# Will this change to a Trainium2 kernel pass its check?

The kernel runs 3 model parts in a row (pe, gru, lumina) on the 8 cores of one Trainium2 chip. It is written with Tile and Bass and kept as a source tree under src/, which a build step joins into one file. The check builds it, runs it in the instruction-level simulator with the race detector on, and compares the outputs with a reference. The source before the change passes.

## The change

~~~diff
--- a/src/common/banks.py
+++ b/src/common/banks.py
@@ -10,7 +10,7 @@
     ("max_first", (1, 2, 3, 4), "att", "att", ("max",)),
     ("score", (3, 4, 5), "att", "att", ("max_first",)),
     ("out", (6, 7), "att", "att", ()),
-    ("mod", (5,), "att", "att", ("score",)),
+    ("mod", (5, 7), "att", "att", ("score", "out")),
     ("own", (1, 2), "att", "att", ("max", "max_first")),
     ("wo0", (0,), "att", "att", ("max",)),
     ("norm0", (1, 2), "att", "att", ("max", "max_first", "own")),
--- a/src/lumina/mod.py
+++ b/src/lumina/mod.py
@@ -1,7 +1,8 @@
 from src.common import banks, vectors
 from src.common.names import ACT, P
 from src.lumina.config import GAIN_A, GAIN_M, KC, SHIFT_A, SHIFT_M
-BANK = banks.of("mod")
+BANKS = banks.of("mod")
+THIRD = 384
 def vector(k, which, c=0, count=1):
     at = KC * which + c
     return k.sb.l_mod[:, :, :].rearrange("p r j -> p (r j)")[:, at : at + count]
@@ -14,21 +15,27 @@
     k.pool.chain(nc.gpsimd.tensor_mul(sb.l_c0[:, :], sb.l_th[:, :], cond))
     k.pool.chain(nc.gpsimd.tensor_add(sb.l_c0[:, :], sb.l_c0[:, :], cond))
     return k.pool.mark(nc.gpsimd.tensor_scalar_mul(sb.l_silu[:, :], sb.l_c0[:, :], 0.5))
-def chunk(k, j, silu):
-    nc, sb = k.nc, k.sb
+def rows(k, silu, part):
+    nc, sb, n = k.nc, k.sb, THIRD
     k.pe.after(k.pool, silu)
     for i in range(3):
         k.stream.wait(k.pe, f"l_mod{i}")
+    ps = sb.bank(BANKS[part % 2])[:, 0:n]
     for c in range(KC):
-        inst = nc.tensor.matmul(sb.bank(BANK)[:, j : j + 1], lhsT=sb.l_w_mod[:, c, j * P : (j + 1) * P], rhs=sb.l_silu[:, c : c + 1], start=(c == 0), stop=(c == KC - 1))
-    return inst
-def columns(k, silu, blocks):
-    for j in blocks:
-        inst = chunk(k, j, silu)
+        j, lhs = c % 4, sb.l_silu[:, c : c + 1].broadcast_to([P, 32])
+        rhs = sb.l_w_mod[:, c, part * n : (part + 1) * n]
+        inst = nc.tensor.matmul(ps[32 * j : 32 * j + 32], lhsT=lhs, rhs=rhs, start=c < 4, stop=c >= KC - 4, skip_group_check=True)
+    k.act.after(k.pe, k.pe.mark(inst))
+    return k.act.mark(nc.scalar.copy(sb.l_mrow[:, part * n : (part + 1) * n], ps))
+def columns(k, mark):
+    nc, sb = k.nc, k.sb
+    k.pe.after(k.act, mark)
+    for j in range(9):
+        inst = nc.tensor.matmul(sb.bank(BANKS[1])[:, j : j + 1], lhsT=sb.l_mrow[:, j * P : (j + 1) * P], rhs=sb.k_32th[:, :], start=True, stop=True)
     return k.pe.mark(inst)
 def keep(k, mark):
     k.dve.after(k.pe, mark)
-    return k.dve.mark(k.nc.vector.tensor_add(k.sb.l_modown[:, :], k.sb.bank(BANK)[:, 0:9], vectors.col(k, "lumina_b_mod", 0, 9)))
+    return k.dve.mark(k.nc.vector.tensor_add(k.sb.l_modown[:, :], k.sb.bank(BANKS[1])[:, 0:9], vectors.col(k, "lumina_b_mod", 0, 9)))
 def send(k, read, past):
     for line, m in (*past, (k.dve, read)):
         k.pool.after(line, m)
--- a/src/lumina/plan.py
+++ b/src/lumina/plan.py
@@ -11,6 +11,7 @@
     ("l_w_up", W0 + 59904, (P, 12, 512), BF, "gru", "l_ff"),
     ("l_w_down", W0 + 72192, (P, 4, 1536), BF, "gru", "l_down"),
     ("l_silu", 3264, (P, 12), BF, "start", "wo"),
+    ("l_mrow", A0 + 52736, (P, 1152), BF, "att", "att"),
     ("l_modown", 3296, (P, 9), F32, "start", "gru"),
     ("l_mod", 3360, (P, 8, 9), F32, "start", "end"),
     ("l_g1", 3648, (P, 12), F32, "start", "end"),
--- a/src/pe/first.py
+++ b/src/pe/first.py
@@ -1,5 +1,4 @@
 from src.common import banks, rope, vectors
-from src.common.warm import warm
 from src.lumina import mod
 from src.pe import attention, norm, project
 from src.pe.config import CHUNKS, TILES, by_block
@@ -28,18 +27,19 @@
     def turn(self, t):
         norm.turn(self.k, self.n, t, banks.of("tile"), project.BANK_SPARE, IDLE.get(t, 0))
     def bias(self):
-        project.fold_bias(self.k, self.fold, self.loads.qkv, self.loads.early)
+        for load in (self.loads.qkv, self.loads.early):
+            load.done(self.k.pe)
+        project.fold_bias(self.k, self.fold)
+    def columns(self):
+        project.fold_columns(self.k, self.fold)
     def gain(self):
-        project.fold_gain(self.k, self.fold, self.loads.early)
-    def more_gain(self):
-        project.fold_more(self.k, self.fold)
+        project.fold_gain(self.k, self.fold, self.loads.qkv, self.loads.early)
     def ready(self, i):
-        self.k.pe.after(self.k.act, self.fold.bias)
         self.k.pe.after(self.k.act, self.n.copied[min(4 * i + 3, TILES - 1)])
         for pair in self.fold.scaled:
             self.k.pe.after(*pair)
     def product(self, i, which):
-        project.product(self.k, self.p, i, CHUNKS[i], which)
+        project.product(self.k, self.p, i, CHUNKS[i], which, self.fold)
     def value_product(self, i, *tiles):
         self.marks[i] = project.value_product(self.k, self.p, i, CHUNKS[i], tiles)
     def values(self, i):
@@ -74,17 +74,16 @@
     f.stats(3)
     f.scale(2)
     f.turn(2)
+    f.scale(3)
+    f.turn(3)
+    f.gain()
+    f.bias()
     f.stats(4)
-    f.bias()
-    f.scale(3)
-    f.gain()
-    f.turn(3)
-    f.more_gain()
     f.spread(0, 0, 1, 2, 3)
+    f.columns()
     f.stats(5)
     f.scale(4)
     f.stats(6)
-    warm(k, project.BANK_SPARE, 6)
     f.ready(0)
     f.product(0, 1)
     f.turn(4)
--- a/src/pe/layer.py
+++ b/src/pe/layer.py
@@ -39,7 +39,7 @@
         k.pool.after(k.dve, projected.turns[2, 0].raw)
         k.sp.after(k.pool, k.pool.mark(nc.gpsimd.memset(sb.pe_xo[:, 1], 0.0)))
         load.own_rows(k, loads.own)
-        k.stream.each(down, 3, 2)
+        k.stream.each(down, 3, 2, [(k.pe, k.mod)])
     projected.late[2] = load_behind_projections
     def after_maxes():
         own.append(output.Own(k, loads.own, s.wide.read[s.wide.count - 1]))
@@ -47,15 +47,17 @@
         own.append(t)
         products = [lambda m=m: t.products(range(m, m + 2), free) for m in range(0, 8, 2)]
         return [*own[0].calls(), *products, lambda: t.residual(own[0].mark)]
-    def columns(*blocks):
-        k.mod = mod.columns(k, projected.silu, blocks)
-    for i in range(5):
-        projected.beside[i] = lambda i=i: columns(*range(2 * i, min(2 * i + 2, 9)))
-    projected.beside[5] = lambda: read.append(mod.keep(k, k.mod))
+    def columns():
+        k.mod = mod.columns(k, rows[-1])
+        read.append(mod.keep(k, k.mod))
+    rows = []
+    for i in range(3):
+        projected.beside[i] = lambda i=i: rows.append(mod.rows(k, projected.silu, i))
+    projected.beside[4] = columns
     attention.run(k, projected, s, after_maxes, read)
     (own, first_tokens), read = own, read[0]
     k.x.off(k.sp, "mix2")
-    k.stream.each(down_last, 2, 8, [(k.pe, k.mod)])
+    k.stream.each(down_last, 2, 8)
     h2, parts = output.run(k, s, own.mark, first_tokens, lambda i, ready: mlp.first_part(k, i, ready), lambda mark, cols: mlp.move_residual(k, mark, cols))
     mod.send(k, read, [h2])
     act = mlp.up(k, h2, parts)
--- a/src/pe/plan.py
+++ b/src/pe/plan.py
@@ -5,16 +5,17 @@
 DN_COLS = 6 * P
 ROWS = (
     ("w_qkv", W_QKV, (P, 3, 8, P), BF, "start", "qkv"),
+    ("w_qkvg", W_DN + 27648, (P, 3, 8, P), BF, "start", "qkv"),
     ("w_o", W_O, (P, 8, 1024), BF, "start", "wo"),
     ("w_up", W_UP, (P, 8, 8, 512), BF, "start", "up"),
     ("w_dn_last", W_DN, (P, 32, 2 * P), BF, "att", "l_wo"),
     ("w_dn", W_DN + 16384, (P, 32, DN_COLS), BF, "att", "down"),
     ("pe_x", X_TILES, (P, 10, 1024), BF, "start", "qkv"),
     ("pe_hT", A0, (P, 8, 1280), BF, "start", "qkv"),
-    ("pe_hn", W_DN + 32768, (P, 4, 1024), BF, "start", "qkv"),
+    ("pe_hn", W_DN + 33792, (P, 4, 1024), BF, "start", "qkv"),
     ("pe_qb", A0 + 20736, (P, 2, 2, 512), BF, "start", "qkv"),
     ("pe_t1", A0 + 26624, (P, 2, 512), BF, "start", "qkv"),
-    ("pe_t2", W_DN + 40960, (P, 2, 512), BF, "start", "qkv"),
+    ("pe_t2", W_DN + 41984, (P, 2, 512), BF, "start", "qkv"),
     ("pe_cvb", A0 + 28672, (P, P), F32, "start", "qkv"),
     ("pe_qa", A0 + 29184, (P, 2, 1280), BF, "start", "att"),
     ("pe_ka", A0 + 34304, (P, 2, 1280), BF, "start", "att"),
@@ -24,7 +25,7 @@
     ("pe_mixall", A0 + 49664, (P, 8, 160), BF, "start", "wo"),
     ("v_bqkv", A0 + 53504, (1, 3, P), BF, "start", "qkv"),
     ("pe_angn", A0 + 52224, (P, 2, 10, 32), BF, "start", "qkv"),
-    ("pe_angx", W_DN + 43008, (P, 8, 2, 32, 2), BF, "start", "qkv"),
+    ("pe_angx", A0 + 42080, (P, 8, 2, 32, 2), BF, "start", "qkv"),
     ("pe_PT0", A0, (P, 10, 512), BF, "att", "att"),
     ("pe_PT1", A0 + 10240, (P, 10, 512), BF, "att", "att"),
     ("pe_m2", A0 + 20480, (P, 2, 4, 2), F32, "att", "att"),
--- a/src/pe/project.py
+++ b/src/pe/project.py
@@ -2,14 +2,12 @@
 from src.common.names import ACT, ALU, P
 from src.pe.config import KC
 BANK_Q, BANK_K, BANKS_TURN, BANK_V, BANK_SPARE = (banks.of(n) for n in ("q", "k", "pair", "v", "spare"))
-BY_ACT, BY_DVE = range(2), (range(2, 4), range(4, KC))
+BY_DVE, BY_POOL = range(5), range(5, KC)
 class Fold:
-    scaled, bias = [], 0
-def fold_bias(k, f, weights, early):
+    scaled, bias, cqk = [], 0, 0
+def fold_bias(k, f):
     nc, sb = k.nc, k.sb
-    weights.done(k.pe)
-    early.done(k.pe)
-    ps, pv = sb.bank(BANK_Q), sb.bank(BANK_K)[:, 0:P]
+    ps, pv = sb.bank(BANKS_TURN[0]), sb.bank(BANKS_TURN[1])[:, 0:P]
     for i in range(2):
         for c in range(KC):
             nc.tensor.matmul(ps[:, i : i + 1], lhsT=sb.w_qkv[:, i, c], rhs=sb.v_ba[:, c : c + 1], start=(c == 0), stop=False)
@@ -20,33 +18,32 @@
     f.v = k.pe.mark(nc.tensor.matmul(pv, lhsT=sb.k_ones[0:1, :], rhs=sb.v_bqkv[:, 2], start=False, stop=True))
     k.act.after(k.pe, f.v)
     f.bias = k.act.mark(nc.scalar.copy(sb.pe_cvb[:, :], pv))
-def fold_gain(k, f, early):
+def fold_columns(k, f):
+    k.dve.after(k.pe, f.qk)
+    f.cqk = k.dve.mark(k.nc.vector.tensor_copy(k.sb.v_cqk[:, :], k.sb.bank(BANKS_TURN[0])[:, 0:2]))
+def fold_gain(k, f, weights, early):
     nc, sb = k.nc, k.sb
     early.done(k.dve)
     gains = k.dve.chain(nc.vector.tensor_copy(sb.v_gaf[:, :], sb.v_ga[:, :]))
-    k.act.after(k.dve, gains)
-    for c in BY_ACT:
-        inst = nc.scalar.activation(out=sb.w_qkv[:, :, c], in_=sb.w_qkv[:, :, c], func=ACT.Copy, scale=sb.v_gaf[:, c : c + 1])
-    f.scaled = [(k.act, k.act.mark(inst))]
-    k.dve.after(k.pe, f.v)
-    nc.vector.tensor_copy(sb.v_cqk[:, :], sb.bank(BANK_Q)[:, 0:2])
-    fold_more(k, f, BY_DVE[0])
-def fold_more(k, f, chunks=BY_DVE[1]):
-    for c in chunks:
-        inst = k.nc.vector.tensor_scalar_mul(k.sb.w_qkv[:, :, c], k.sb.w_qkv[:, :, c], k.sb.v_gaf[:, c : c + 1])
-    f.scaled.append((k.dve, k.dve.mark(inst)))
+    for line, engine, chunks in ((k.dve, nc.vector, BY_DVE), (k.pool, nc.gpsimd, BY_POOL)):
+        weights.done(line)
+        line.after(k.dve, gains)
+        for c in chunks:
+            inst = engine.tensor_scalar_mul(sb.w_qkvg[:, :, c], sb.w_qkv[:, :, c], sb.v_gaf[:, c : c + 1])
+        f.scaled.append((line, line.mark(inst)))
 class Chunks:
     def __init__(self):
         self.raw, self.angled, self.turns, self.values = {}, {}, {}, {}
-def product(k, s, i, chunk, which):
+def product(k, s, i, chunk, which, f):
     nc, sb = k.nc, k.sb
     _, _, t0, n, _, _ = chunk
     ps = sb.bank((BANK_Q, BANK_K)[which])[:, 0:n]
     k.pe.after(k.act, s.raw.get((i - 1, which)))
     for c in range(KC):
-        inst = nc.tensor.matmul(ps, lhsT=sb.w_qkv[:, which, c], rhs=sb.pe_hT[:, c, t0 : t0 + n], start=(c == 0), stop=(c == KC - 1))
+        inst = nc.tensor.matmul(ps, lhsT=sb.w_qkvg[:, which, c], rhs=sb.pe_hT[:, c, t0 : t0 + n], start=(c == 0), stop=(c == KC - 1))
     k.act.after(k.pe, k.pe.mark(inst))
     k.act.after(k.dve, s.angled.get((i - 2, which)))
+    k.act.after(k.dve, f.cqk)
     s.raw[i, which] = k.act.mark(nc.scalar.activation(out=sb.pe_qb[:, i % 2, which, 0:n], in_=ps, func=ACT.Identity, bias=sb.v_cqk[:, which : which + 1], scale=1.0))
 def value_product(k, s, i, chunk, tiles):
     nc, sb = k.nc, k.sb
@@ -56,7 +53,7 @@
     for t in tiles:
         for c in range(KC):
             at = t0 + t * P
-            inst = nc.tensor.matmul(ps[:, t * P : (t + 1) * P], lhsT=sb.pe_hT[:, c, at : at + P], rhs=sb.w_qkv[:, 2, c], start=(c == 0), stop=(c == KC - 1))
+            inst = nc.tensor.matmul(ps[:, t * P : (t + 1) * P], lhsT=sb.pe_hT[:, c, at : at + P], rhs=sb.w_qkvg[:, 2, c], start=(c == 0), stop=(c == KC - 1))
     return k.pe.mark(inst)
 def angled(k, s, i, chunk, tables, which):
     sb = k.sb
~~~

## Review

Nothing has been printed yet beyond the diff. The diff adds w_qkvg and moves pe_hn, pe_t2 and pe_angx in src/pe/plan.py, and adds l_mrow in src/lumina/plan.py. Which tensors lie at those offsets, with what sizes and phases?

~~~text
$ cat -n src/pe/plan.py | sed -n '1,70p'
1	from src.common.names import BF, F32, P
2	from src.pe.config import FIRST
3	W_QKV, W_O, W_UP, W_DN, A0 = 4096, 10240, 26624, 92160, 157696
4	X_TILES = W_DN + 45056
5	DN_COLS = 6 * P
6	ROWS = (
7	    ("w_qkv", W_QKV, (P, 3, 8, P), BF, "start", "qkv"),
8	    ("w_o", W_O, (P, 8, 1024), BF, "start", "wo"),
9	    ("w_up", W_UP, (P, 8, 8, 512), BF, "start", "up"),
10	    ("w_dn_last", W_DN, (P, 32, 2 * P), BF, "att", "l_wo"),
11	    ("w_dn", W_DN + 16384, (P, 32, DN_COLS), BF, "att", "down"),
12	    ("pe_x", X_TILES, (P, 10, 1024), BF, "start", "qkv"),
13	    ("pe_hT", A0, (P, 8, 1280), BF, "start", "qkv"),
14	    ("pe_hn", W_DN + 32768, (P, 4, 1024), BF, "start", "qkv"),
15	    ("pe_qb", A0 + 20736, (P, 2, 2, 512), BF, "start", "qkv"),
16	    ("pe_t1", A0 + 26624, (P, 2, 512), BF, "start", "qkv"),
17	    ("pe_t2", W_DN + 40960, (P, 2, 512), BF, "start", "qkv"),
18	    ("pe_cvb", A0 + 28672, (P, P), F32, "start", "qkv"),
19	    ("pe_qa", A0 + 29184, (P, 2, 1280), BF, "start", "att"),
20	    ("pe_ka", A0 + 34304, (P, 2, 1280), BF, "start", "att"),
21	    ("pe_va", A0 + 39424, (P, 10, 2, 66), BF, "start", "att"),
22	    ("pe_cosT", A0 + 44544, (P, 1280), BF, "start", "qkv"),
23	    ("pe_sinT", A0 + 47104, (P, 1280), BF, "start", "qkv"),
24	    ("pe_mixall", A0 + 49664, (P, 8, 160), BF, "start", "wo"),
25	    ("v_bqkv", A0 + 53504, (1, 3, P), BF, "start", "qkv"),
26	    ("pe_angn", A0 + 52224, (P, 2, 10, 32), BF, "start", "qkv"),
27	    ("pe_angx", W_DN + 43008, (P, 8, 2, 32, 2), BF, "start", "qkv"),
28	    ("pe_PT0", A0, (P, 10, 512), BF, "att", "att"),
29	    ("pe_PT1", A0 + 10240, (P, 10, 512), BF, "att", "att"),
30	    ("pe_m2", A0 + 20480, (P, 2, 4, 2), F32, "att", "att"),
31	    ("pe_m1", A0 + 20608, (P, 2, 4), BF, "att", "att"),
32	    ("pe_mixt", A0 + 20672, (P, 4, P), BF, "att", "att"),
33	    ("pe_rl", A0 + 21696, (P, 2, 4), F32, "att", "att"),
34	    ("pe_mix", A0 + 24768, (P, 8, 160), BF, "att", "wo"),
35	    ("pe_xo", A0 + 44544, (P, 2, 1024), BF, "att", "att"),
36	    ("pe_x2e", W_QKV, (P, 8, 160), F32, "att", "up"),
37	    ("pe_x2", A0, (P, 8, 160), F32, "up", "l_wo"),
38	    ("pe_c0", A0 + 21728, (P, 8, FIRST), F32, "att", "wo"),
39	    ("pe_x2b0", A0 + 27328, (P, 8, FIRST), BF, "att", "att"),
40	    ("pe_sq0", A0 + 42080, (P, 8, FIRST), BF, "att", "wo"),
41	    ("pe_h2a", A0 + 43104, (P, 8, FIRST), BF, "att", "wo"),
42	    ("pe_rs0", A0 + 52224, (P, 2, FIRST), F32, "att", "wo"),
43	    ("pe_x2b", A0 + 5120, (P, 8, 96), BF, "wo", "wo"),
44	    ("pe_c", A0 + 7680, (P, 8, 64), F32, "wo", "wo"),
45	    ("pe_cb", A0 + 11776, (P, 8, 32), F32, "wo", "wo"),
46	    ("pe_sq", A0 + 12800, (P, 8, 96), BF, "wo", "wo"),
47	    ("pe_h2", A0 + 15360, (P, 8, 96), BF, "wo", "up"),
48	    ("pe_rstd", A0 + 17920, (P, 2, 96), F32, "wo", "wo"),
49	    ("pe_hid", A0 + 29184, (P, 32, 160), BF, "wo", "l_wo"),
50	    ("pe_y0", A0 + 19200, (P, 8, 160), BF, "down", "l_wo"),
51	    ("pe_y0n", A0 + 21760, (P, 2, 1024), BF, "down", "l_wo"),
52	)
~~~

The diff's rows, with the bases printed here, give w_qkvg bytes W_DN+27648 to 33792 (3*8*128*2=6144), pe_hn 33792 to 41984, pe_t2 41984 to 44032, pe_angx A0+42080 to 44128 between pe_va's end 42064 and pe_cosT 44544. l_mrow covers A0+52736 to 55040, over pe_angn and v_bqkv. Which other plan rows use these regions?

~~~text
$ grep -rnE '\(P, .*"(start|qkv|att|wo|gru|up|down|end|l_wo)", "|^[A-Z0-9_, ]+ = .*(W0|A0|[0-9]{4})|FIRST.*=|k_32th|32th|v_cqk"|v_gaf"' src
src/pe/config.py:2:TOKENS, WIDTH, HIDDEN = 1280, 1024, 4096
src/pe/config.py:8:CHUNKS = ((0, 4, 0, 512, 64, 0), (4, 4, 512, 512, 64, 64), (8, 2, 1024, 256, 32, 128))
src/pe/config.py:9:FIRST = 64
src/pe/mlp.py:6:BANKS, BANKS_FIRST, BANKS_DOWN = banks.of("up"), banks.of("up0"), banks.of("down")
src/pe/plan.py:3:W_QKV, W_O, W_UP, W_DN, A0 = 4096, 10240, 26624, 92160, 157696
src/pe/plan.py:4:X_TILES = W_DN + 45056
src/pe/plan.py:7:    ("w_qkv", W_QKV, (P, 3, 8, P), BF, "start", "qkv"),
src/pe/plan.py:8:    ("w_o", W_O, (P, 8, 1024), BF, "start", "wo"),
src/pe/plan.py:9:    ("w_up", W_UP, (P, 8, 8, 512), BF, "start", "up"),
src/pe/plan.py:10:    ("w_dn_last", W_DN, (P, 32, 2 * P), BF, "att", "l_wo"),
src/pe/plan.py:11:    ("w_dn", W_DN + 16384, (P, 32, DN_COLS), BF, "att", "down"),
src/pe/plan.py:12:    ("pe_x", X_TILES, (P, 10, 1024), BF, "start", "qkv"),
src/pe/plan.py:13:    ("pe_hT", A0, (P, 8, 1280), BF, "start", "qkv"),
src/pe/plan.py:14:    ("pe_hn", W_DN + 32768, (P, 4, 1024), BF, "start", "qkv"),
src/pe/plan.py:15:    ("pe_qb", A0 + 20736, (P, 2, 2, 512), BF, "start", "qkv"),
src/pe/plan.py:16:    ("pe_t1", A0 + 26624, (P, 2, 512), BF, "start", "qkv"),
src/pe/plan.py:17:    ("pe_t2", W_DN + 40960, (P, 2, 512), BF, "start", "qkv"),
src/pe/plan.py:18:    ("pe_cvb", A0 + 28672, (P, P), F32, "start", "qkv"),
src/pe/plan.py:19:    ("pe_qa", A0 + 29184, (P, 2, 1280), BF, "start", "att"),
src/pe/plan.py:20:    ("pe_ka", A0 + 34304, (P, 2, 1280), BF, "start", "att"),
src/pe/plan.py:21:    ("pe_va", A0 + 39424, (P, 10, 2, 66), BF, "start", "att"),
src/pe/plan.py:22:    ("pe_cosT", A0 + 44544, (P, 1280), BF, "start", "qkv"),
src/pe/plan.py:23:    ("pe_sinT", A0 + 47104, (P, 1280), BF, "start", "qkv"),
src/pe/plan.py:24:    ("pe_mixall", A0 + 49664, (P, 8, 160), BF, "start", "wo"),
src/pe/plan.py:26:    ("pe_angn", A0 + 52224, (P, 2, 10, 32), BF, "start", "qkv"),
src/pe/plan.py:27:    ("pe_angx", W_DN + 43008, (P, 8, 2, 32, 2), BF, "start", "qkv"),
src/pe/plan.py:28:    ("pe_PT0", A0, (P, 10, 512), BF, "att", "att"),
src/pe/plan.py:29:    ("pe_PT1", A0 + 10240, (P, 10, 512), BF, "att", "att"),
src/pe/plan.py:30:    ("pe_m2", A0 + 20480, (P, 2, 4, 2), F32, "att", "att"),
src/pe/plan.py:31:    ("pe_m1", A0 + 20608, (P, 2, 4), BF, "att", "att"),
src/pe/plan.py:32:    ("pe_mixt", A0 + 20672, (P, 4, P), BF, "att", "att"),
src/pe/plan.py:33:    ("pe_rl", A0 + 21696, (P, 2, 4), F32, "att", "att"),
src/pe/plan.py:34:    ("pe_mix", A0 + 24768, (P, 8, 160), BF, "att", "wo"),
src/pe/plan.py:35:    ("pe_xo", A0 + 44544, (P, 2, 1024), BF, "att", "att"),
src/pe/plan.py:36:    ("pe_x2e", W_QKV, (P, 8, 160), F32, "att", "up"),
src/pe/plan.py:37:    ("pe_x2", A0, (P, 8, 160), F32, "up", "l_wo"),
src/pe/plan.py:38:    ("pe_c0", A0 + 21728, (P, 8, FIRST), F32, "att", "wo"),
src/pe/plan.py:39:    ("pe_x2b0", A0 + 27328, (P, 8, FIRST), BF, "att", "att"),
src/pe/plan.py:40:    ("pe_sq0", A0 + 42080, (P, 8, FIRST), BF, "att", "wo"),
src/pe/plan.py:41:    ("pe_h2a", A0 + 43104, (P, 8, FIRST), BF, "att", "wo"),
(133 lines in all)
~~~

The answer was cut at 40 of 133 lines; it showed FIRST=64, so pe_rs0 (2*64*4=512) ends at A0+52736 where l_mrow begins, and showed no plan of lumina. Following the l_mrow hunk: where do lumina tiles lie, which meet w_qkvg, pe_angx or l_mrow?

~~~text
$ cat -n src/lumina/plan.py | sed -n '1,50p'
1	from src.common.names import BF, F32, P
2	from src.pe.plan import A0, W_DN
3	W0 = 68608
4	V0 = 4096
5	L0, L1 = A0, A0 + 29184 + 18048
6	ROWS = (
7	    ("l_w_qkv", W0, (P, 12, 576), BF, "down", "l_qkv"),
8	    ("l_w_o", W0 + 13824, (P, 2, 1536), BF, "down", "l_wo"),
9	    ("l_w_mod", W_DN, (P, 12, 1152), BF, "start", "qkv"),
10	    ("l_w_gate", W0 + 47616, (P, 12, 512), BF, "gru", "l_ff"),
11	    ("l_w_up", W0 + 59904, (P, 12, 512), BF, "gru", "l_ff"),
12	    ("l_w_down", W0 + 72192, (P, 4, 1536), BF, "gru", "l_down"),
13	    ("l_silu", 3264, (P, 12), BF, "start", "wo"),
14	    ("l_modown", 3296, (P, 9), F32, "start", "gru"),
15	    ("l_mod", 3360, (P, 8, 9), F32, "start", "end"),
16	    ("l_g1", 3648, (P, 12), F32, "start", "end"),
17	    ("l_g2", 3712, (P, 12), F32, "start", "end"),
18	    ("l_th", 3776, (P, 12), F32, "start", "gru"),
19	    ("l_c0", 3872, (P, 12), F32, "start", "gru"),
20	    ("l_nT", L0 + 25856, (P, 6, 32), BF, "l_in", "l_in"),
21	    ("l_cx", L0 + 26240, (P, 6, 32), F32, "l_in", "l_in"),
22	    ("l_sqx", L0 + 27008, (P, 6, 32), BF, "l_in", "l_in"),
23	    ("l_rx", L0 + 27392, (P, 2, 32), F32, "l_in", "l_in"),
24	    ("l_nall", L0 + 7680, (P, 8, 6, 32), BF, "up", "l_qkv"),
25	    ("l_sh", 3936, (P, 12), BF, "start", "end"),
26	    ("l_brow", W0 + 22272, (P, 576), BF, "gru", "l_qkv"),
27	    ("l_f0", L0 + 5120, (P, 576), F32, "gru", "l_in"),
28	    ("l_f1", L0 + 10752, (P, 576), F32, "gru", "l_in"),
29	    ("l_f2", L0 + 13056, (P, 576), F32, "gru", "l_in"),
30	    ("l_f3", L0 + 15360, (P, 576), F32, "gru", "l_in"),
31	    ("l_f4", L0 + 52480, (P, 576), F32, "gru", "l_in"),
32	    ("l_f5", W0 + 19968, (P, 576), F32, "gru", "l_in"),
33	    ("l_xT", L1, (P, 12, 32), BF, "l_in", "l_wo"),
34	    ("l_angx", W0 + 84480, (P, 8, 2, 32, 2), BF, "gru", "l_in"),
35	    ("l_angn", L0 + 7424, (P, 2, 2, 32), BF, "up", "l_in"),
36	    ("l_cosT", W0 + 86784, (P, 256), BF, "gru", "l_qkv"),
37	    ("l_sinT", W0 + 87296, (P, 256), BF, "gru", "l_qkv"),
38	    ("l_recv", V0, (P, 8, 384), BF, "l_in", "l_down"),
39	    ("l_h2all", V0 + 6144, (P, 8, 12, 32), BF, "l_in", "l_ff"),
40	    ("l_sq", V0 + 18432, (P, 3, 256), BF, "l_qkv", "l_qkv"),
41	    ("l_rs", V0 + 19968, (P, 3, 256), F32, "l_qkv", "l_qkv"),
42	    ("l_ln", V0 + 23040, (P, 3, 256), F32, "l_qkv", "l_qkv"),
43	    ("l_qg", V0 + 26112, (P, 3, 256), BF, "l_qkv", "l_qkv"),
44	    ("l_t1", V0 + 27648, (P, 3, 256), BF, "l_qkv", "l_qkv"),
45	    ("l_t2", V0 + 29184, (P, 3, 256), BF, "l_qkv", "l_qkv"),
46	    ("l_qa", W_DN + 19456, (P, 3, 256), BF, "gru", "l_att"),
47	    ("l_ka", W_DN + 20992, (P, 3, 256), BF, "gru", "l_att"),
48	    ("l_va", W_DN + 22528, (P, 2, 3, 128), BF, "gru", "l_att"),
49	    ("l_PT", V0 + 35328, (P, 3, 2, 256), BF, "l_att", "l_att"),
50	    ("l_lnr", V0 + 38400, (P, 2, 256), F32, "l_att", "l_att"),
~~~

The diff changes src/pe/layer.py around load_behind_projections, passes the pair (k.pe, k.mod) with the down pieces and drops it from down_last. Which transfers, waits and orders stand around these lines?

~~~text
$ cat -n src/pe/layer.py | sed -n '1,75p'
1	from src.common import consts, tables, vectors
2	from src.common.lines import Batch
3	from src.gru import layer as gru_layer
4	from src.lumina import layer as lumina_layer
5	from src.lumina import load as lumina_load
6	from src.lumina import mod
7	from src.pe import attention, first, load, mlp, output
8	from src.pe.config import TILES
9	class Loads:
10	    def __init__(self, k):
11	        tc = k.tc
12	        self.early, self.late, self.consts, self.qkv = (Batch(tc, n) for n in ("early", "late", "consts", "qkv"))
13	        self.angles, self.own = Batch(tc, "angles"), Batch(tc, "own")
14	        self.x = [Batch(tc, f"x{t}") for t in range(TILES)]
15	def start(k):
16	    loads = Loads(k)
17	    load.x_and_weights(k, loads.x, loads.qkv, lambda: vectors.load_early(k, loads.early))
18	    consts.load(k, loads.consts)
19	    tables.use(k, tables.GATES)
20	    load.angles(k, loads.angles)
21	    k.pid = k.nc.partition_id()
22	    for key, out, in_ in lumina_load.mod_weights(k):
23	        k.stream.push(key, out, in_)
24	    vectors.load_late(k, loads.late)
25	    return loads
26	def run(k):
27	    nc, sb = k.nc, k.sb
28	    loads = start(k)
29	    loads.x[TILES - 1].done(k.sp)
30	    down, down_last = load.down_weights(k)
31	    for key, out, in_ in (*load.output_weights(k), *load.up_weights(k)):
32	        k.stream.push(key, out, in_)
33	    projected, s = first.run(k, loads)
34	    own, read = [], []
35	    def load_behind_projections():
36	        k.sp.after(k.pe, projected.last)
37	        k.sp.after(k.pe, projected.turns[2, 0].turned)
38	        k.sp.after(k.dve, projected.turns[2, 0].raw)
39	        k.pool.after(k.dve, projected.turns[2, 0].raw)
40	        k.sp.after(k.pool, k.pool.mark(nc.gpsimd.memset(sb.pe_xo[:, 1], 0.0)))
41	        load.own_rows(k, loads.own)
42	        k.stream.each(down, 3, 2)
43	    projected.late[2] = load_behind_projections
44	    def after_maxes():
45	        own.append(output.Own(k, loads.own, s.wide.read[s.wide.count - 1]))
46	        t, free = output.Tokens(k, 0, k.dve), [s.narrow.read[s.narrow.count - 1]]
47	        own.append(t)
48	        products = [lambda m=m: t.products(range(m, m + 2), free) for m in range(0, 8, 2)]
49	        return [*own[0].calls(), *products, lambda: t.residual(own[0].mark)]
50	    def columns(*blocks):
51	        k.mod = mod.columns(k, projected.silu, blocks)
52	    for i in range(5):
53	        projected.beside[i] = lambda i=i: columns(*range(2 * i, min(2 * i + 2, 9)))
54	    projected.beside[5] = lambda: read.append(mod.keep(k, k.mod))
55	    attention.run(k, projected, s, after_maxes, read)
56	    (own, first_tokens), read = own, read[0]
57	    k.x.off(k.sp, "mix2")
58	    k.stream.each(down_last, 2, 8, [(k.pe, k.mod)])
59	    h2, parts = output.run(k, s, own.mark, first_tokens, lambda i, ready: mlp.first_part(k, i, ready), lambda mark, cols: mlp.move_residual(k, mark, cols))
60	    mod.send(k, read, [h2])
61	    act = mlp.up(k, h2, parts)
62	    tables.use(k, tables.GATES)
63	    for line in (k.act, k.dve):
64	        k.x.departed(line, k.x.so_far())
65	        k.x.off(line, "mix2")
66	    gru_layer.prefetch(k, lumina_load.projection_weights(k))
67	    lumina_layer.prefetch_early(k)
68	    k.gains = mod.gains(k)
69	    entry = gru_layer.Entry(k, gru_layer.small_loads(k, [(k.pe, k.up_done[0])]))
70	    angles = lumina_layer.Angles(k)
71	    y = mlp.down(k, act, entry.chunk)
72	    return y, entry, angles
~~~

Lumina lines show l_w_mod over W_DN to W_DN+27648 (12*1152*2), ending where w_qkvg starts. The diff of src/pe/layer.py has k.mod used in late[2] and set in beside[4], but does not show when each runs. Where are late, beside, k.mod, down_weights and the stream's each defined or called?

~~~text
$ grep -rnE '\.late\b|beside|k\.mod\b|self\.mod\b|down_weights|def (each|push|wait|off|after|done|mark|chain|last)\b|late\[|k_32th|l_w_mod|v_bqkv|pe_angn|pe_angx' src
src/main.py:18:        self.up_done, self.wo_done, self.down_done, self.cols, self.mod, self.norms, self.send_free = {}, 0, 0, 0, 0, None, ()
src/pe/first.py:16:        self.angles, self.fold, self.marks, self.tables = rope.Tables(k.sb.pe_angx, project.BANK_SPARE), project.Fold(), {}, {}
src/pe/first.py:50:        jobs = [(sb.pe_angn[:, a, c[0] : c[0] + c[1]], by_block(out, c)) for a, out in enumerate((sb.pe_cosT, sb.pe_sinT))]
src/pe/first.py:57:        k.cols = vectors.turn(k, self.loads.late, project.BANK_SPARE)
src/pe/first.py:151:    p.beside = [*(none,) * 6, value_product]
src/pe/first.py:152:    p.late = {0: queries, 1: lambda: f.values(2)}
src/pe/layer.py:12:        self.early, self.late, self.consts, self.qkv = (Batch(tc, n) for n in ("early", "late", "consts", "qkv"))
src/pe/layer.py:24:    vectors.load_late(k, loads.late)
src/pe/layer.py:30:    down, down_last = load.down_weights(k)
src/pe/layer.py:43:    projected.late[2] = load_behind_projections
src/pe/layer.py:51:        k.mod = mod.columns(k, projected.silu, blocks)
src/pe/layer.py:53:        projected.beside[i] = lambda i=i: columns(*range(2 * i, min(2 * i + 2, 9)))
src/pe/layer.py:54:    projected.beside[5] = lambda: read.append(mod.keep(k, k.mod))
src/pe/layer.py:58:    k.stream.each(down_last, 2, 8, [(k.pe, k.mod)])
src/pe/project.py:16:        inst = nc.tensor.matmul(ps[:, i : i + 1], lhsT=sb.v_bqkv[:, i], rhs=sb.k_ones[0:1, 0:1], start=False, stop=True)
src/pe/project.py:20:    f.v = k.pe.mark(nc.tensor.matmul(pv, lhsT=sb.k_ones[0:1, :], rhs=sb.v_bqkv[:, 2], start=False, stop=True))
src/pe/plan.py:25:    ("v_bqkv", A0 + 53504, (1, 3, P), BF, "start", "qkv"),
src/pe/plan.py:26:    ("pe_angn", A0 + 52224, (P, 2, 10, 32), BF, "start", "qkv"),
src/pe/plan.py:27:    ("pe_angx", W_DN + 43008, (P, 8, 2, 32, 2), BF, "start", "qkv"),
src/pe/attention.py:119:    for call in p.beside:
src/pe/attention.py:124:    beside = len(maxes)
src/pe/attention.py:130:        if i in p.late:
src/pe/attention.py:131:            p.late[i]()
src/pe/attention.py:132:        while maxes and len(maxes) > beside - (i + 1 - WAIT) * beside / (len(units) - SPARE - WAIT):
src/pe/load.py:15:        batch.load(k.nc.sync, k.sb.pe_angn[:, i], k.ins[name][:, :].rearrange("(t p) d -> p t d", p=128))
src/pe/load.py:28:def down_weights(k):
src/gru/layer.py:30:    def beside(parts):
src/gru/layer.py:33:    steps.run(k, g, entry.last, {0: start, 4: beside((angles, fold.shift)), 5: seed}, fills)
src/schedule.py:25:        g, late = gru.run(k, entry, weights.beside, folded, angles.make)
src/common/lines.py:7:    def mark(self, inst):
src/common/lines.py:11:    def chain(self, inst):
src/common/lines.py:15:    def after(self, line, value):
src/common/lines.py:26:    def done(self, line):
src/common/stream.py:8:    def push(self, key, out, in_, free=(), most=LANES):
src/common/stream.py:21:    def each(self, loads, most, chunks, free=()):
src/common/stream.py:25:    def wait(self, line, key):
src/common/consts.py:9:    ("k_32th", 3968, (P, 1), BF, "start", "end"),
src/common/consts.py:27:    nc.gpsimd.memset(sb.k_32th[:, :], 1 / 32)
src/common/vectors.py:40:        batch.load(engine, sb.v_bqkv[:, i], ins[name][:].rearrange("(r p) -> r p", r=1))
src/common/exchange.py:44:    def off(self, line, key):
(47 lines in all)
~~~

The grep placed beside at src/pe/attention.py:119-132 and late at line 131, with main.py:18 presetting k.mod to 0 and k_32th as 1/32 per partition. In what order do the entries of beside and late run, and what stands between them?

~~~text
$ cat -n src/pe/attention.py | sed -n '76,155p'
76	    rec = sb.pe_rl[:, h, 0:tiles]
77	    k.dve.after(k.pe, s.weighed[j, h, TILES - 1])
78	    k.dve.after(k.pe, s.turned.get(j - 1))
79	    k.dve.chain(k.nc.vector.reciprocal(rec, out[:, :, 64]))
80	    wide = rec.unsqueeze(2).broadcast_to([P, tiles, 64])
81	    s.divided[job] = k.dve.mark(k.nc.vector.tensor_mul(sb.pe_mixt[:, 0:tiles, 64 * h : 64 * h + 64], out[:, :, 0:64], wide))
82	def turn(k, s, j):
83	    sb, tiles = k.sb, CHUNKS[j][3] // P
84	    k.pe.after(k.dve, s.divided[j, 1])
85	    for t in range(tiles):
86	        inst = k.nc.tensor.transpose(turned(k, j, t), sb.pe_mixt[:, t], sb.k_ident[:, :])
87	    s.turned[j] = k.pe.mark(inst)
88	def turned(k, j, t):
89	    bank, at = (BANKS_OUT[1 - t], 0) if j == LAST else (BANKS_OUT[1], t)
90	    return k.sb.bank_bf(bank)[:, at * P : (at + 1) * P]
91	def keep(k, s, j):
92	    sb, nc, (_, _, _, n, each, own) = k.sb, k.nc, CHUNKS[j]
93	    s.kept[j] = []
94	    parts = ((0, 1, k.act, nc.scalar.copy), (1, 1, k.dve, nc.vector.tensor_copy)) if j == LAST else ((0, n // P, k.dve, nc.vector.tensor_copy),)
95	    for t, tiles, line, copy in parts:
96	        owners = P // each
97	        src = k.sb.bank_bf(BANKS_OUT[1 - t])[:, 0 : tiles * P].rearrange("p (c w) -> p c w", w=each)
98	        line.after(k.pe, s.turned[j])
99	        s.kept[j].append((line, line.mark(copy(sb.pe_mix[:, owners * t : owners * (t + tiles), own : own + each], src))))
100	    for pair in s.kept[j]:
101	        k.pool.after(*pair)
102	    k.x.scatter(f"mix{j}", sb.pe_mixall[:, :, own : own + each], sb.pe_mix[:, :, own : own + each], apart=j == LAST)
103	def begin(k, p, n):
104	    for which in range(2):
105	        p.turns[0, which].hold(k.pe)
106	    k.pe.after(k.pool, p.blank)
107	    k.pe.after(k.act, n.copied[TILES - 1])
108	    return State(k)
109	def run(k, p, s, after_maxes, read):
110	    for i in (1, 2):
111	        p.turns[i, 1].hold(k.pe)
112	    for which in range(2):
113	        k.pe.after(k.act, p.raw[2, which])
114	    k.pe.after(*s.early_ring.read[s.early_ring.count - 1])
115	    tables.use(k, tables.ATTENTION)
116	    maxes = s.maxes
117	    units = [unit for job in JOBS for unit in units_of(job)]
118	    later, last = defaultdict(list), []
119	    for call in p.beside:
120	        maxes.pop(0)()
121	        call()
122	    k.pe.after(*s.wide_first.read[s.wide_first.count - 1])
123	    k.pe.after(k.dve, read[0])
124	    beside = len(maxes)
125	    for i in range(len(units) + 2 + TURN):
126	        for call in later[i]:
127	            call()
128	        if i < len(units):
129	            score(k, s, *units[i])
130	        if i in p.late:
131	            p.late[i]()
132	        while maxes and len(maxes) > beside - (i + 1 - WAIT) * beside / (len(units) - SPARE - WAIT):
133	            maxes.pop(0)()
134	            if not maxes:
135	                last = after_maxes()
136	        if last:
137	            last.pop(0)()
138	        if 2 <= i < len(units) + 2:
139	            job, t, tiles = units[i - 2]
140	            k.pe.after(k.dve, p.values[2])
141	            value(k, s, job, t, tiles)
142	            if t + tiles == TILES:
143	                later[i + DIVIDE].append(lambda job=job: divide(k, s, job))
144	                if job[1] == 1:
145	                    later[i + TURN] += [lambda j=job[0]: turn(k, s, j), lambda j=job[0]: keep(k, s, j)]
146	    for call in last:
147	        call()
148	    return s
~~~

The lines show beside runs in order at attention.py:119-121, one maxes entry before each, before any late at 130, so k.mod is set by then. mod.rows reuses bank BANKS[0] for parts 0 and 2 with no wait on the act copy. From src/pe/attention.py:116, what does State and a maxes entry make PE wait for, and where do the bank readers come from?

~~~text
$ cat -n src/pe/attention.py | sed -n '1,75p'
1	from collections import defaultdict
2	from src.common import banks, softmax, tables
3	from src.common.names import AXIS, P
4	from src.pe.config import CHUNKS, SCALE, TILES
5	PIECES = ((0, 512), (512, 768))
6	BANKS_NARROW, BANKS_WIDE, BANKS_FIRST = banks.of("max")[:1], banks.of("max")[1:2], banks.of("max_first")[::2]
7	BANKS_SCORE, BANKS_OUT, BANKS_EARLY = banks.of("score"), banks.of("out"), banks.of("tile")
8	JOBS = [(j, h) for j in range(len(CHUNKS)) for h in range(2)]
9	LAST = len(CHUNKS) - 1
10	EACH = 65
11	WAIT, SPARE = 2, 11
12	EARLY = 2
13	DIVIDE, TURN = 1, 2
14	class State:
15	    def __init__(self, k):
16	        self.narrow, self.wide, self.wide_first = (softmax.Pass(slots) for slots in (BANKS_NARROW, BANKS_WIDE, BANKS_FIRST))
17	        self.score_ring, self.early_ring = softmax.Pass(BANKS_SCORE), softmax.Pass(BANKS_EARLY)
18	        self.rows, self.scored, self.weighed, self.divided, self.turned, self.kept = {}, {}, {}, {}, {}, {}
19	        self.first, self.maxes, row = [], [], None
20	        for i, job in enumerate(JOBS):
21	            first, second, finish = max_units(k, self, job, i < EARLY)
22	            self.first += first if i < EARLY else []
23	            units = second if i < EARLY else [unit for pair in zip(first, second) for unit in pair]
24	            self.maxes += [*units[:2], *([row] if row else []), *units[2:]]
25	            row = finish
26	        self.maxes += [lambda: None, row]
27	    def early(self, k, count):
28	        for _ in range(count):
29	            self.first.pop(0)()
30	def max_units(k, s, job, early):
31	    sb, nc = k.sb, k.nc
32	    j, h = job
33	    _, _, t0, n, _, _ = CHUNKS[j]
34	    tiles = n // P
35	    m, marks = sb.pe_m1[:, h, 0:tiles], []
36	    def unit(t, i):
37	        k0, width = PIECES[i]
38	        ring = ((s.early_ring if early else s.narrow), (s.wide if s.score_ring.count else s.wide_first))[i]
39	        softmax.max_unit(k, ring, sb.pe_qa[:, h, t0 + t * P : t0 + (t + 1) * P], sb.pe_ka[:, h], k0, width, sb.pe_m2[:, h, t, i : i + 1])
40	        if (t, i) == (tiles - 1, 1):
41	            k.dve.after(*ring.read[ring.count - 1])
42	            marks.append(k.dve.mark(nc.vector.reduce_max(out=m, in_=sb.pe_m2[:, h, 0:tiles], axis=AXIS.X)))
43	    def finish():
44	        s.rows[job] = k.act, softmax.max_rows(k, m, marks[0], tiles, s.narrow, sb.pe_qa[64:65, h, t0 : t0 + n], k.act)
45	    return [lambda t=t: unit(t, 0) for t in range(tiles)], [lambda t=t: unit(t, 1) for t in range(tiles)], finish
46	def units_of(job):
47	    tiles = 512 // CHUNKS[job[0]][3]
48	    return [(job, t, tiles) for t in range(0, TILES, tiles)]
49	def score(k, s, job, t, tiles):
50	    sb, (j, h) = k.sb, job
51	    _, _, t0, n, _, _ = CHUNKS[j]
52	    probs = (sb.pe_PT0, sb.pe_PT1)[h]
53	    if t == 0:
54	        k.pe.after(*s.rows[job])
55	    free = (k.pe, s.weighed.get((j - 1, h, t + tiles - 1)))
56	    keys = [sb.pe_ka[:, h, u * P : (u + 1) * P] for u in range(t, t + tiles)]
57	    s.scored[job, t] = softmax.score_unit(k, s.score_ring, sb.pe_qa[:, h, t0 : t0 + n], keys, n, SCALE, probs[:, t : t + tiles, 0:n], free)
58	def outputs(k, job):
59	    tiles = CHUNKS[job[0]][3] // P
60	    return k.sb.bank(BANKS_OUT[job[1]])[:, 0 : tiles * EACH].rearrange("p (t e) -> p t e", e=EACH)
61	def value(k, s, job, t, tiles):
62	    sb, (j, h) = k.sb, job
63	    n = CHUNKS[j][3]
64	    probs, out = (sb.pe_PT0, sb.pe_PT1)[h], outputs(k, job)
65	    if t == 0:
66	        k.pe.after(k.dve, s.divided.get((j - 1, h)))
67	        for pair in s.kept.get(j - 1, ()) if h == 1 else ():
68	            k.pe.after(*pair)
69	    for u in range(t, t + tiles):
70	        inst = softmax.weigh_unit(k, out, sb.pe_va[:, u, h, 0:EACH], probs[:, u, 0:n], s.scored[job, t], u == 0, u == TILES - 1)
71	    s.weighed[j, h, t + tiles - 1] = k.pe.mark(inst)
72	def divide(k, s, job):
73	    sb, (j, h) = k.sb, job
74	    out = outputs(k, job)
75	    tiles = out.shape[1]
~~~

The first.py lines of the earlier grep show beside built at 151 and late at 152. Following the diff's first.py hunk: which engine order, banks and tiles do bias, gain, spread, the projections and the maxes fillers have before attention starts?

~~~text
$ cat -n src/pe/first.py | sed -n '10,89p'
10	    part, value = ((sb.pe_qa[64:128, h, cols], 0.0), (sb.pe_ka[64:128, h, cols], 1.0), (sb.pe_va[:, :, :, 64:65], 1.0))[i // 4]
11	    k.pool.after(k.pool, k.pool.n)
12	    return k.pool.chain(k.nc.gpsimd.memset(part, value))
13	class First:
14	    def __init__(self, k, loads):
15	        self.k, self.loads, self.n, self.p = k, loads, norm.Norm(), project.Chunks()
16	        self.angles, self.fold, self.marks, self.tables = rope.Tables(k.sb.pe_angx, project.BANK_SPARE), project.Fold(), {}, {}
17	    def stats(self, *tiles):
18	        for t in tiles:
19	            norm.stats(self.k, self.n, t, self.loads.x[t])
20	            norm.rows(self.k, self.n, t)
21	            if t <= 3:
22	                self.blank(t + 2)
23	    def blank(self, *parts):
24	        for i in parts:
25	            self.p.blank = blank(self.k, i)
26	    def scale(self, t):
27	        norm.scale(self.k, self.n, t)
28	    def turn(self, t):
29	        norm.turn(self.k, self.n, t, banks.of("tile"), project.BANK_SPARE, IDLE.get(t, 0))
30	    def bias(self):
31	        project.fold_bias(self.k, self.fold, self.loads.qkv, self.loads.early)
32	    def gain(self):
33	        project.fold_gain(self.k, self.fold, self.loads.early)
34	    def more_gain(self):
35	        project.fold_more(self.k, self.fold)
36	    def ready(self, i):
37	        self.k.pe.after(self.k.act, self.fold.bias)
38	        self.k.pe.after(self.k.act, self.n.copied[min(4 * i + 3, TILES - 1)])
39	        for pair in self.fold.scaled:
40	            self.k.pe.after(*pair)
41	    def product(self, i, which):
42	        project.product(self.k, self.p, i, CHUNKS[i], which)
43	    def value_product(self, i, *tiles):
44	        self.marks[i] = project.value_product(self.k, self.p, i, CHUNKS[i], tiles)
45	    def values(self, i):
46	        project.values(self.k, self.p, i, CHUNKS[i], self.marks[i], self.fold.bias)
47	    def spread(self, i, *parts):
48	        sb, c = self.k.sb, CHUNKS[i]
49	        self.loads.angles.done(self.k.pool)
50	        jobs = [(sb.pe_angn[:, a, c[0] : c[0] + c[1]], by_block(out, c)) for a, out in enumerate((sb.pe_cosT, sb.pe_sinT))]
51	        self.make = self.angles.spread(self.k, jobs, parts)
52	    def table(self, i):
53	        self.tables[i] = self.make()
54	    def vectors(self):
55	        k = self.k
56	        k.pe.after(k.act, self.angles.copied)
57	        k.cols = vectors.turn(k, self.loads.late, project.BANK_SPARE)
58	        self.p.silu = mod.condition(k, (k.pool, k.cols))
59	        self.angles.copied = k.act.n
60	    def angled(self, i, which):
61	        project.angled(self.k, self.p, i, CHUNKS[i], self.tables[i], which)
62	    def summed(self, i, which, line=None, bank=None):
63	        project.summed(self.k, self.p, i, CHUNKS[i], which, line or self.k.act, bank)
64	def run(k, loads):
65	    f = First(k, loads)
66	    loads.consts.done(k.pe)
67	    f.blank(0, 1)
68	    f.stats(0, 1)
69	    f.scale(0)
70	    f.turn(0)
71	    f.stats(2)
72	    f.scale(1)
73	    f.turn(1)
74	    f.stats(3)
75	    f.scale(2)
76	    f.turn(2)
77	    f.stats(4)
78	    f.bias()
79	    f.scale(3)
80	    f.gain()
81	    f.turn(3)
82	    f.more_gain()
83	    f.spread(0, 0, 1, 2, 3)
84	    f.stats(5)
85	    f.scale(4)
86	    f.stats(6)
87	    warm(k, project.BANK_SPARE, 6)
88	    f.ready(0)
89	    f.product(0, 1)
~~~

The attention lines show a wide unit using wide_first while score_ring.count is 0, and each job with its finish; first.py stopped at line 89, so the products after that line were not shown. With the rest of run: what order and what banks, and is any maxes entry taken before p.beside is set?

~~~text
$ cat -n src/pe/first.py | sed -n '89,160p'
89	    f.product(0, 1)
90	    f.turn(4)
91	    f.product(0, 0)
92	    f.scale(5)
93	    f.turn(5)
94	    f.table(0)
95	    f.stats(7)
96	    f.spread(1, 0, 1)
97	    f.scale(6)
98	    f.turn(6)
99	    f.value_product(0, 0, 1)
100	    f.stats(8)
101	    f.spread(1, 2, 3)
102	    f.scale(7)
103	    f.turn(7)
104	    f.value_product(0, 2, 3)
105	    f.angled(0, 1)
106	    f.angled(0, 0)
107	    f.stats(9)
108	    f.scale(8)
109	    f.summed(0, 1)
110	    f.summed(0, 0, k.dve)
111	    f.table(1)
112	    f.spread(2, 0, 1, 2, 3)
113	    f.blank(6, 7, 8)
114	    f.ready(1)
115	    f.product(1, 1)
116	    f.turn(8)
117	    f.scale(9)
118	    f.turn(9)
119	    f.angled(1, 1)
120	    f.product(1, 0)
121	    s = attention.begin(k, f.p, f.n)
122	    s.early(k, 2)
123	    f.summed(1, 1)
124	    f.table(2)
125	    f.ready(2)
126	    f.product(2, 1)
127	    f.angled(1, 0)
128	    s.early(k, 2)
129	    f.values(0)
130	    f.summed(1, 0)
131	    f.product(2, 0)
132	    f.angled(2, 1)
133	    s.early(k, 1)
134	    f.vectors()
135	    f.summed(2, 1)
136	    s.early(k, 1)
137	    f.value_product(1, 0, 1)
138	    s.early(k, 2)
139	    f.value_product(1, 2, 3)
140	    f.values(1)
141	    p = f.p
142	    k.norms, p.tables = f.n, f.tables[2]
143	    def value_product():
144	        f.value_product(2, 0, 1)
145	        p.last = f.marks[2]
146	    def queries():
147	        f.angled(2, 0)
148	        k.pe.after(k.pool, k.cols)
149	        f.summed(2, 0, bank=project.BANK_SPARE)
150	    none = lambda: None
151	    p.beside = [*(none,) * 6, value_product]
152	    p.late = {0: queries, 1: lambda: f.values(2)}
153	    return p, s
~~~

From softmax.Pass, max_unit and max_rows called at src/pe/attention.py:16-44: on which engine's mark does PE wait before it writes a ring slot, and does such a wait cover the act copy of mod.rows part 0 before part 2?

~~~text
$ cat -n src/common/softmax.py | sed -n '1,50p'
1	from src.common.names import ACT, AXIS, P
2	class Pass:
3	    def __init__(self, banks):
4	        self.banks, self.count, self.written, self.read = banks, 0, {}, {}
5	    def take(self, k):
6	        u = self.count
7	        self.count += 1
8	        if u >= len(self.banks):
9	            k.pe.after(*self.read[u - len(self.banks)])
10	        return u, self.banks[u % len(self.banks)]
11	def max_unit(k, ring, q, keys, k0, n, out):
12	    nc = k.nc
13	    u, bank = ring.take(k)
14	    ps = k.sb.bank(bank, -(-n // 512))
15	    for at in range(0, n, 512):
16	        m = min(512, n - at)
17	        inst = nc.tensor.matmul(ps[:, at : at + m], lhsT=q, rhs=keys[:, k0 + at : k0 + at + m], start=True, stop=True)
18	    ring.written[u] = k.pe.mark(inst)
19	    k.dve.after(k.pe, ring.written[u])
20	    ring.read[u] = (k.dve, k.dve.mark(nc.vector.reduce_max(out=out, in_=ps[:, 0:n], axis=AXIS.X)))
21	def max_rows(k, m, mark, count, ring, q_row, copier):
22	    nc = k.nc
23	    u, bank = ring.take(k)
24	    ps = k.sb.bank(bank)[:, 0 : count * P]
25	    k.pe.after(k.dve, mark)
26	    for i in range(count):
27	        lhs = m[:, i : i + 1].broadcast_to([P, P])
28	        inst = nc.tensor.matmul(ps[:, i * P : (i + 1) * P], lhsT=lhs, rhs=k.sb.k_minus[:, :], start=True, stop=True)
29	    ring.written[u] = k.pe.mark(inst)
30	    copier.after(k.pe, ring.written[u])
31	    copy = nc.scalar.copy if copier is k.act else nc.vector.tensor_copy
32	    ring.read[u] = (copier, copier.mark(copy(q_row, ps[64:65])))
33	    return ring.read[u][1]
34	def score_unit(k, ring, q, keys, n, scale, probs, probs_free):
35	    nc = k.nc
36	    u, bank = ring.take(k)
37	    ps = k.sb.bank(bank)[:, 0 : len(keys) * n].rearrange("p (t n) -> p t n", n=n)
38	    for t, tile in enumerate(keys):
39	        inst = nc.tensor.matmul(ps[:, t], lhsT=tile, rhs=q, start=True, stop=True)
40	    ring.written[u] = k.pe.mark(inst)
41	    k.act.after(k.pe, ring.written[u])
42	    k.act.after(*probs_free)
43	    ring.read[u] = (k.act, k.act.mark(nc.scalar.activation(out=probs, in_=ps, func=ACT.Exp, scale=scale)))
44	    return ring.read[u][1]
45	def value_unit(k, out, values, probs, probs_mark, first, last):
46	    k.pe.after(k.act, probs_mark)
47	    return k.pe.mark(k.nc.tensor.matmul(out, lhsT=values, rhs=probs, start=first, stop=last))
48	def weigh_unit(k, out, values, probs, mark, first, last):
49	    k.pe.after(k.act, mark)
50	    for t in range(out.shape[1]):
~~~

The changed mod entry takes banks 5 and 7, named in the diff's src/common/banks.py hunk. Which banks do q, k, v, pair, spare, tile and the rest hold, and which of them meet banks 5 and 7?

~~~text
$ cat -n src/common/banks.py | sed -n '1,60p'
1	from src.common.stages import STAGES
2	ROWS = (
3	    ("tile", (0, 1), "start", "qkv", ()),
4	    ("q", (2,), "start", "qkv", ()),
5	    ("k", (3,), "start", "qkv", ()),
6	    ("pair", (4, 5), "start", "qkv", ()),
7	    ("v", (6,), "start", "qkv", ()),
8	    ("spare", (7,), "start", "qkv", ()),
9	    ("max", (0, 1, 2), "att", "att", ()),
10	    ("max_first", (1, 2, 3, 4), "att", "att", ("max",)),
11	    ("score", (3, 4, 5), "att", "att", ("max_first",)),
12	    ("out", (6, 7), "att", "att", ()),
13	    ("mod", (5,), "att", "att", ("score",)),
14	    ("own", (1, 2), "att", "att", ("max", "max_first")),
15	    ("wo0", (0,), "att", "att", ("max",)),
16	    ("norm0", (1, 2), "att", "att", ("max", "max_first", "own")),
17	    ("wo1", (0,), "wo", "wo", ()),
18	    ("norm1", (1, 2), "wo", "wo", ()),
19	    ("up0", (3, 4, 0, 1), "wo", "up", ("wo1", "norm1")),
20	    ("wo2", (5,), "wo", "wo", ()),
21	    ("norm2", (6, 7), "wo", "wo", ()),
22	    ("up", (2, 5, 6, 7), "up", "up", ()),
23	    ("down", (0, 1, 2, 3), "down", "down", ()),
24	    ("rows0", (4, 7), "gru_out", "gru_out", ()),
25	    ("gate_rx", (0, 1), "gru", "gru", ()),
26	    ("gate_z", (2, 3), "gru", "gru", ()),
27	    ("gate_h", (4,), "gru", "gru", ()),
28	    ("state", (5, 6), "down", "gru", ()),
29	    ("warm_gru", (7,), "gru", "gru", ()),
30	    ("shift", (7, 3), "gru", "gru", ("gate_z", "warm_gru")),
31	    ("angles", (1,), "gru", "gru", ("gate_rx",)),
32	    ("late", (1, 3), "gru", "gru_out", ("gate_rx", "gate_z", "shift", "angles")),
33	    ("norm_x", (0, 2), "gru_out", "l_in", ()),
34	    ("rows1_late", (5,), "gru_out", "l_in", ()),
35	    ("down_last", (5,), "l_in", "l_qkv", ("rows1_late",)),
36	    ("warm_in", (3,), "l_in", "l_in", ()),
37	    ("pack", (0, 1, 2), "l_qkv", "l_qkv", ()),
38	    ("mean", (3, 4), "l_qkv", "l_qkv", ()),
39	    ("l_v", (6, 7), "l_qkv", "l_qkv", ()),
40	    ("l_score", (0, 1, 2), "l_att", "l_att", ()),
41	    ("l_max", (3, 4, 6), "l_att", "l_att", ()),
42	    ("l_out", (3, 4, 5), "l_att", "l_att", ("l_max",)),
43	    ("l_row", (7, 2), "l_att", "l_att", ("l_score",)),
44	    ("warm_att", (7,), "l_att", "l_att", ("l_row",)),
45	    ("early", (7,), "l_att", "l_att", ("l_row", "warm_att")),
46	    ("part", (0, 1, 2, 6), "l_wo", "l_wo", ()),
47	    ("sum", (7, 0), "l_wo", "l_wo", ("part",)),
48	    ("rows1_early", (2,), "l_wo", "l_wo", ("part",)),
49	    ("l_norm", (3, 4), "l_wo", "l_wo", ()),
50	    ("warm_wo2", (5,), "l_wo", "l_wo", ()),
51	    ("down_late", (5,), "l_wo", "l_wo", ("warm_wo2",)),
52	    ("shift2", (6,), "l_wo", "l_wo", ("part",)),
53	    ("rows0_late", (6,), "l_wo", "l_wo", ("part", "shift2")),
54	    ("gate", (0, 2), "l_ff", "l_ff", ()),
55	    ("gated", (1, 6), "l_ff", "l_ff", ()),
56	    ("part2", (3, 4, 5, 7), "l_down", "l_down", ()),
57	    ("sum2", (0, 6), "l_down", "l_down", ()),
58	    ("rows2", (1, 2, 3, 4), "l_down", "l_down", ("part2",)),
59	)
60	def checked(rows):
~~~

Softmax shows ring.take waits for the earlier reader, which is DVE in max_unit; wide_first holds banks 1 and 3, each unit two banks wide. Of the wide units before mod.rows part 2, only unit 2 has a ring wait, for DVE's read of unit 0, so no ACT mark was seen there. Does Line.mark or after, in src/common/lines.py from the earlier grep, add any other wait?

~~~text
$ cat -n src/common/lines.py | sed -n '1,45p'
1	class Line:
2	    def __init__(self, tc, engine, name):
3	        self.e, self.name = engine, name
4	        self.sem = tc.alloc_semaphore(f"line_{name}")
5	        self.n = 0
6	        self.seen = {}
7	    def mark(self, inst):
8	        inst.then_inc(self.sem, 1)
9	        self.n += 1
10	        return self.n
11	    def chain(self, inst):
12	        value = self.mark(inst)
13	        self.after(self, value)
14	        return value
15	    def after(self, line, value):
16	        if value and self.seen.get(line.name, 0) < value:
17	            self.e.wait_ge(line.sem, value)
18	            self.seen[line.name] = value
19	class Batch:
20	    def __init__(self, tc, name):
21	        self.name, self.sem, self.n = name, tc.alloc_semaphore(f"batch_{name}"), 0
22	    def load(self, engine, out, in_):
23	        engine.dma_start(out=out, in_=in_).then_inc(self.sem, 16)
24	        self.n += 16
25	        return self
26	    def done(self, line):
27	        if line.seen.get(self.name, 0) < self.n:
28	            line.e.wait_ge(self.sem, self.n)
29	            line.seen[self.name] = self.n
~~~

The lines.py lines show that mark only increments and after only emits a stated wait. The reuse of bank 5 by mod.rows part 2 therefore has no printed wait for the ACT copy of part 0. What does the check report for the changed kernel?

## Verdict

1. The change replaces the direct column matmuls with three mod.rows parts in banks 5, 7, 5, each copied by ACT to l_mrow, then mod.columns in bank 7.
2. Before, mod's results in bank 5 had one reader, mod.keep on DVE. Now part 2 overwrites what ACT copies from part 0. rows waits for Pool's silu and the streams, not for the ACT mark; columns waits for ACT only after part 2.
3. attention.py:119-121 puts wide units 1 and 2 between the parts. softmax.py:9 makes unit 2 wait for DVE's read of unit 0 (softmax.py:20), which waits for PE, not ACT. The max_rows entry, read by ACT, is seventh. lines.py:7-18 adds no implicit wait on another engine's mark. Part 2 and the copy of part 0 are unordered: this weighs most and comes out as a data race.
4. Bank 7: columns waits for the last ACT copy, and attention.py:123 waits for keep before values. Closed. wide_first uses banks 1 to 4, so the wide units between the parts stay off bank 5; score holds bank 5 too, but its units start at attention.py:129, after the beside loop.
5. k.mod is set in beside[4], before late[2], so the down wait has a value. Closed.
6. w_qkvg starts at l_w_mod's end, W_DN+27648, and ends at pe_hn's start, 33792; pe_angx ends at A0+44128, below pe_cosT. Closed. Open: neighbours of l_mrow above A0+54272, the split of down_weights, and the partition-sliced accumulation groups.

Forecast: data race.

## The check

~~~text
tile_stack_pe_gru_lumina.py: 47 modules, 2393 lines
E   concourse.bass_interp.WorkerRaceCondition: Worker process crashed during simulation: 1 (exit code 1), 2 (exit code 1), 3 (exit code 1), 4 (exit code 1), 5 (exit code 1), 6 (exit code 1), 7 (exit code 1), 8 (exit code 1)
E   Worker 1 raised bass_rust.PsumBankConflict: PSUM bank conflict (core 0): PE WRITE(psum_banks) and the earlier Activation READ(psum_banks) both use PSUM bank 5, partitions 0-31, and nothing orders them: the earlier instruction is Activation instruction #36 and engine PE is only synchronized with Activation instructions through #35. Two engines may not access one 2048-byte PSUM bank within the same 32-partition quadrant at the same time, reads included and whether or not their bytes overlap (here partitions 0-127 on Activation and 0-31 on PE): the bank is one single-ported RAM per partition and the hardware does not arbitrate. On trn2 the NEFF runs to completion and NRT reports TRAINIUM_NC_ERROR_TYPE_PSUM_COLLISION (NRT_EXEC_COMPLETED_WITH_ERR, code 1004), a colliding read can return corrupted data and a colliding Activation or DVE write is mostly dropped; measured for every pairing of a PE write, an Activation read or write and a DVE read or write in one block, clean across quadrants and across banks. Order the two with a semaphore wait, or put them on different banks. (neuron-cc'
E   Prior Instruction I-924 : ACT TensorCopy wait:S[line_pe]>=41 out=[dt.bfloat16@timed_kernel/l_mrow_182_set:[[1152, 128], [1, 384]]] in=[dt.float32@psum_banks_set+2560:[[4096, 128], [1, 384]]]  update:S[line_act]++1 layer=timed_kernel
E   Current Instruction I-948 :  PE Matmult out=[dt.float32@psum_banks_set+2560:[[4096, 32], [1, 384]]] in=[dt.bfloat16@timed_kernel/l_w_mod_177_set+768:[[13824, 128], [1, 384]], dt.bfloat16@timed_kernel/l_silu_181_set:[[12, 128], [0, 32]]] start_tensor_calc=True stop_tensor_calc=False tile_size=(128, 32) tile_position=(0, 0)  layer=timed_kernel
E   Prior READ AP: PhysicalAccessPattern(ap=[[4096, 128], [1, 384]], offset=2560, dtype=dt.float32, dynamic_ap_info=None, memref='psum_banks', memsetref='psum_banks_set', shape_register=None, bass_ap=None)
E   Current WRITE AP: PhysicalAccessPattern(ap=[[4096, 32], [1, 384]], offset=2560, dtype=dt.float32, dynamic_ap_info=None, memref='psum_banks', memsetref='psum_banks_set', shape_register=None, bass_ap=None)
E   Prior Instruction Traceback:
E     File "test_sim_stack_pe_gru_lumina.py", line 1161, in test_tile_stack_pe_gru_lumina
E       _rtest()
E     File "test_sim_stack_pe_gru_lumina.py", line 867, in test_tile_stack_pe_gru_lumina
E       _ret = tile_stack_pe_gru_lumina_kernel(tc, ins, outs)
E     File "src/main.py:35, in tile_stack_pe_gru_lumina_kernel
E       schedule__run(k)
E     File "src/schedule.py:15, in schedule__run
E       schedule__stages(k)
E     File "src/schedule.py:21, in schedule__stages
E       y, entry, angles = pe_layer__run(k)
E     File "src/pe/layer.py:57, in pe_layer__run
E       pe_attention__run(k, projected, s, after_maxes, read)
E     File "src/pe/attention.py:121, in pe_attention__run
E       call()
E     File "src/pe/layer.py:55, in <lambda>
E       projected.beside[i] = lambda i=i: rows.append(lumina_mod__rows(k, projected.silu, i))
E     File "src/lumina/mod.py:29, in lumina_mod__rows
E       return k.act.mark(nc.scalar.copy(sb.l_mrow[:, part * n : (part + 1) * n], ps))
E   Current Instruction Traceback:
E     File "test_sim_stack_pe_gru_lumina.py", line 1161, in test_tile_stack_pe_gru_lumina
E       _rtest()
E     File "test_sim_stack_pe_gru_lumina.py", line 867, in test_tile_stack_pe_gru_lumina
E       _ret = tile_stack_pe_gru_lumina_kernel(tc, ins, outs)
E     File "src/main.py:35, in tile_stack_pe_gru_lumina_kernel
E       schedule__run(k)
E     File "src/schedule.py:15, in schedule__run
E       schedule__stages(k)
E     File "src/schedule.py:21, in schedule__stages
E       y, entry, angles = pe_layer__run(k)
E     File "src/pe/layer.py:57, in pe_layer__run
E       pe_attention__run(k, projected, s, after_maxes, read)
E     File "src/pe/attention.py:121, in pe_attention__run
E       call()
...
E       projected.beside[i] = lambda i=i: rows.append(lumina_mod__rows(k, projected.silu, i))
E     File "src/lumina/mod.py:27, in lumina_mod__rows
E       inst = nc.tensor.matmul(ps[32 * j : 32 * j + 32], lhsT=lhs, rhs=rhs, start=c < 4, stop=c >= lumina_config__KC - 4, skip_group_check=True)
E   (The other workers' errors are in this exception's `raised`, and on stderr.)
1 failed
~~~

## Finding the cause

The check named the expected pair: PE write of bank 5 at mod.py:27 after the ACT copy at mod.py:29, unordered. Which waits and callers of mod.rows stand in the changed src, so that the missing one can be added in place?

~~~text
$ grep -rnE 'mod\.rows|def rows\(|k\.pe\.after\(k\.pool, silu|rows\[|BANKS\[part|rows = \[\]|l_mrow' src
src/pe/norm.py:16:def rows(k, s, t):
src/pe/norm.py:27:    s.rows[t] = k.dve.mark(
src/pe/norm.py:34:    k.pe.after(k.dve, s.rows[t])
src/pe/layer.py:51:        k.mod = mod.columns(k, rows[-1])
src/pe/layer.py:53:    rows = []
src/pe/layer.py:55:        projected.beside[i] = lambda i=i: rows.append(mod.rows(k, projected.silu, i))
src/pe/attention.py:44:        s.rows[job] = k.act, softmax.max_rows(k, m, marks[0], tiles, s.narrow, sb.pe_qa[64:65, h, t0 : t0 + n], k.act)
src/pe/attention.py:54:        k.pe.after(*s.rows[job])
src/gru/output.py:36:def rows(k, x, mark, bank, out, line):
src/gru/layer.py:47:    def rows(self):
src/common/arena.py:21:            for b in self.rows[:i]:
src/common/banks.py:63:        for other, others, a, b, _ in rows[:i]:
src/common/banks.py:65:            assert not meet or other in rows[i][4], (other, name)
src/common/vectors.py:44:        batch.load(engine, k.sb.v_rows[COL[name][0] : COL[name][0] + n, :], rows_of(ins[name]))
src/common/vectors.py:48:            batch.load(engine, k.sb.v_rows[at : at + 1, 64 * i : 64 * i + 64], ins[src][:].rearrange("(r p) -> r p", r=1))
src/common/vectors.py:54:    k.act.after(k.pe, k.pe.mark(nc.tensor.transpose(ps, sb.v_rows[0:n, :], sb.k_ident[0:n, 0:n])))
src/lumina/plan.py:14:    ("l_mrow", A0 + 52736, (P, 1152), BF, "att", "att"),
src/lumina/mod.py:18:def rows(k, silu, part):
src/lumina/mod.py:20:    k.pe.after(k.pool, silu)
src/lumina/mod.py:23:    ps = sb.bank(BANKS[part % 2])[:, 0:n]
src/lumina/mod.py:29:    return k.act.mark(nc.scalar.copy(sb.l_mrow[:, part * n : (part + 1) * n], ps))
src/lumina/mod.py:34:        inst = nc.tensor.matmul(sb.bank(BANKS[1])[:, j : j + 1], lhsT=sb.l_mrow[:, j * P : (j + 1) * P], rhs=sb.k_32th[:, :], start=True, stop=True)
src/lumina/attention.py:19:        rows[h] = copier, softmax.max_rows(k, sb.l_m2[:, 2 * h : 2 * h + 2], maxima[h], TILES, ring, sb.l_qa[64:65, h], copier)
src/lumina/attention.py:24:        k.pe.after(*rows[h])
src/lumina/load.py:1:def rows(k, name):
~~~

The grep shows the caller of mod.rows at src/pe/layer.py:55, where rows holds each part's ACT mark, and mod.py:20 as the PE wait beside which the missing one belongs. Does a PE wait for the mark of two parts before clear the bank 5 conflict?

The message names a PE write of PSUM bank 5 (src/lumina/mod.py:27) unordered with the earlier ACT read of bank 5 (mod.py:29). The change's line BANKS[part % 2] sends parts 0 and 2 to bank 5. PE writes part 0 and ACT instruction #36 copies it to l_mrow, but PE is synchronised with ACT only through #35. Between parts 0 and 2 PE runs wide units 1 and 2 and part 1 on bank 7, and unit 2 waits for DVE's read of unit 0 (src/common/softmax.py:9 and 20); no wait there names that ACT mark. mod.columns waits for ACT only after part 2. The mark returned by rows is kept in the list in src/pe/layer.py:55, but no later part uses it.

~~~diff
--- a/src/lumina/mod.py
+++ b/src/lumina/mod.py
@@ -15,9 +15,10 @@
     k.pool.chain(nc.gpsimd.tensor_mul(sb.l_c0[:, :], sb.l_th[:, :], cond))
     k.pool.chain(nc.gpsimd.tensor_add(sb.l_c0[:, :], sb.l_c0[:, :], cond))
     return k.pool.mark(nc.gpsimd.tensor_scalar_mul(sb.l_silu[:, :], sb.l_c0[:, :], 0.5))
-def rows(k, silu, part):
+def rows(k, silu, part, free):
     nc, sb, n = k.nc, k.sb, THIRD
     k.pe.after(k.pool, silu)
+    k.pe.after(k.act, free)
     for i in range(3):
         k.stream.wait(k.pe, f"l_mod{i}")
     ps = sb.bank(BANKS[part % 2])[:, 0:n]
--- a/src/pe/layer.py
+++ b/src/pe/layer.py
@@ -52,7 +52,7 @@
         read.append(mod.keep(k, k.mod))
     rows = []
     for i in range(3):
-        projected.beside[i] = lambda i=i: rows.append(mod.rows(k, projected.silu, i))
+        projected.beside[i] = lambda i=i: rows.append(mod.rows(k, projected.silu, i, rows[i - 2] if i > 1 else 0))
     projected.beside[4] = columns
     attention.run(k, projected, s, after_maxes, read)
     (own, first_tokens), read = own, read[0]
~~~

PE waits for ACT's copy of part 0 before part 2 writes bank 5, so the conflict at mod.py:27 disappears. The check likely passes; the accumulation by partition quadrants and the early down loads have not yet been proved by a run.

~~~text
tile_stack_pe_gru_lumina.py: 47 modules, 2394 lines
Relative error of output 0 in the simulator: 2.945e-03
Relative error of output 1 in the simulator: 4.072e-03
Relative error of output 2 in the simulator: 4.579e-03
1 passed
~~~

The fix was run again with one part left out at a time (lines of the changed kernel):
- src/lumina/mod.py:18: needed; without it: E   TypeError: lumina_mod__rows() takes 3 positional arguments but 4 were given
- src/lumina/mod.py:21: needed; without it: E   concourse.bass_interp.WorkerRaceCondition: Worker process crashed during simulation: 1 (exit code 1), 2 (exit code 1), 3 (exit code 1), 4 (exit code 1), 5 (exit code 1), 6 (exit code 1), 7 (exit c
- src/pe/layer.py:55: needed; without it: E   TypeError: lumina_mod__rows() missing 1 required positional argument: 'free'

## Why

In src/lumina/mod.py, rows picks BANKS[part % 2], so parts 0 and 2 share PSUM bank 5. ACT copies part 0 from that bank to l_mrow, and PE's matmul of part 2 writes the bank again. The wide max unit before part 2 waits for DVE's read of an earlier unit, not for that copy. The check raised PsumBankConflict: the copy was Activation instruction #36, and PE was synchronized only through #35. With k.pe.after(k.act, free), where free is part 0's mark for part 2, the check passed; with that line left out it ended in WorkerRaceCondition again.

In these runs, part 2's write of bank 5 failed while PE had no wait covering ACT's copy of part 0 from that bank, and held once PE waited for that copy's mark.

Read before the verdict: src/pe/plan.py:1-70, src/lumina/plan.py:1-50, src/pe/layer.py:1-75, src/pe/attention.py:76-155, src/pe/attention.py:1-75, src/pe/first.py:10-89, src/pe/first.py:89-160, src/common/softmax.py:1-50, src/common/banks.py:1-60, src/common/lines.py:1-45.
